# Will this change to a Trainium2 kernel pass its check?

The kernel runs 3 model parts in a row (bertb, ebf, cerebras) on the 8 cores of one Trainium2 chip. It is written with Tile and Bass and kept as a source tree under src/, which a build step joins into one file. The check builds it, runs it in the instruction-level simulator with the race detector on, and compares the outputs with a reference. The source before the change passes.

## The change

~~~diff
--- a/src/bertb/attend_order.py
+++ b/src/bertb/attend_order.py
@@ -1,7 +1,6 @@
 from src.bertb import attend, project
 from src.bertb.attend import CHUNKS, N_KEY
 from src.bertb.config import SEG0, T
-from src.common import tables
 PIECES = [(c, u, piece) for c in range(len(CHUNKS)) for u in range(len(attend.units(c))) for piece in range(3)]
 EARLY = 18
 VALUES = [(c, i) for c in range(3) for i in range(project.CHUNKS[c][1] // 128)]
@@ -26,7 +25,6 @@
     nc.tensor.wait_ge(s.act, n.act)
     nc.tensor.wait_ge(s.dve, n.dve)
     nc.tensor.wait_ge(s.pool, 12)
-    tables.load(k, tables.LOG_EXP)
     nc.scalar.wait_ge(s.pe, n.pe)
     nc.vector.wait_ge(s.pe, n.pe)
     for edge in (slice(SEG0 - 4, SEG0), slice(T, T + 8)):
--- a/src/bertb/load.py
+++ b/src/bertb/load.py
@@ -2,13 +2,13 @@
 from src.bertb.config import D, SEG0, SEGS, WIN
 from src.bertb.plan import B_DOWN, B_O, PE_OUT
 def first(k):
-    load(k, k.nc.sync, 0, ("x0", "wk"))
-    load(k, k.nc.scalar, 1, ("x1", "wk", "wq", "x3", "wv"))
+    load(k, k.nc.sync, 0, ("x1", "wk"))
+    load(k, k.nc.scalar, 1, ("x0", "wk", "wq", "x2", "wv"))
     k.nc.sync.wait_ge(k.s.dve, 1)
     for i, name in enumerate("kqv"):
         b = bass.AP(k.ins[f"bertb_b_{name}"], 0, [[192, 1], [1, 192]])
         k.nc.sync.dma_start(out=k.t["rows0"][0:1, 192 * i : 192 * i + 192], in_=b).then_inc(k.s.first["row"], 16)
-    load(k, k.nc.sync, 0, ("wq", "x2", "x4", "wv"))
+    load(k, k.nc.sync, 0, ("wq", "x3", "x4", "wv"))
 def load(k, engine, half, names):
     tiles = k.ins["bertb_x"][:, :].rearrange("(t p) d -> p t d", p=128)
     for name in names:
--- a/src/bertb/plan.py
+++ b/src/bertb/plan.py
@@ -21,6 +21,7 @@
         ("gm_bm", [120, 2, D], BF16, 70208),
         ("pm", [128, 12], F32, 73280),
         ("nm", [128, 16], BF16, 73344),
+        ("bkq", [128, 3], F32, 73376),
         ("y0a", [128, 384], BF16, 73568),
         ("y0b", [120, D], BF16, 75104),
     ]
@@ -41,7 +42,7 @@
         ("tmp1", [120, D], F32, 29952),
     ]
     return A.table(arena, A.WORK, A.END, first + over_xs + ffn)
-PE_PROJECT, PE_ATTEND, PE_VEC, PE_OUT, PE_NORM, PE_UP, PE_DOWN, PE_END = 1, 17, 20, 23, 25, 29, 53, 58
+PE_PROJECT, PE_ATTEND, PE_VEC, PE_OUT, PE_NORM, PE_UP, PE_DOWN, PE_END = 1, 18, 21, 24, 26, 30, 54, 59
 ATT = {"sc": 48, "mx": 48, "nm": 16, "rw": 16, "rc": 5, "st": 50, "ex": 50, "av": 50, "mv": 5}
 B_KQV, B_O, B_DOWN = 0, 576, 1344
 def units(ins):
--- a/src/bertb/project.py
+++ b/src/bertb/project.py
@@ -1,10 +1,12 @@
 from concourse import bass
 from src.bertb.config import HALF, HEAD, SEG0, T
 from src.bertb.plan import B_KQV, PE_ATTEND
-from src.common.mm import accumulate
-from src.common.types import ACT, ALU
+from src.common import tables
+from src.common.mm import accumulate, warm
+from src.common.tally import Tally
+from src.common.types import ACT, ALU, U32
 CHUNKS = ((0, 512), (512, 512), (1024, 256))
-SELECT = 8
+ON_ACT = (1, 3, 5, 7)
 def frames(k, n):
     nc, s, t = k.nc, k.s, k.t
     nc.gpsimd.wait_ge(s.pool, n.pool)
@@ -17,67 +19,79 @@
     for name in ("ka", "kb"):
         nc.gpsimd.memset(t[name][64:65, :], 1.0).then_inc(s.pool, 1)
     return n._replace(pool=n.pool + 8)
-def select(k, n):
-    nc, s, par = k.nc, k.s, k.t["par"]
-    rows = k.t["rows0"][0:1, B_KQV : B_KQV + 576].rearrange("p (i c) -> p i c", i=3)
-    nc.vector.wait_ge(s.first["row"], 48)
-    nc.vector.wait_ge(s.dve, n.dve)
-    for i, (w, p) in enumerate([(rows, 1)] + [(k.t["wkqv"][:, i], 128) for i in range(3)]):
-        if i:
-            nc.vector.wait_ge(s.first["w" + "kqv"[i - 1]], 32)
-        nc.vector.tensor_scalar(w[:, :, 0:64], w[:, :, 0:64], par[0:p, 1:2], None, ALU.mult).then_inc(s.dve, 1)
-        nc.vector.wait_ge(s.dve, n.dve + 2 * i + 1)
-        nc.vector.scalar_tensor_tensor(w[:, :, 0:64], w[:, :, 128:192], par[0:p, 0:1], w[:, :, 0:64], ALU.mult, ALU.add).then_inc(s.dve, 1)
-def transposes(k, n, lo, hi):
-    nc, s, t = k.nc, k.s, k.t
-    for i in range(lo, hi):
-        bank = i % 4
-        nc.tensor.wait_ge(s.first[f"x{i // 2}"], 16)
-        if i >= 4:
-            nc.tensor.wait_ge(s.act if i % 2 else s.dve, (n.act if i % 2 else n.dve) + evacs(i - 4))
-        for c in range(6):
-            op = nc.tensor.transpose(k.arena.bank16(bank, 128, 128, 128 * c), t["xs"][:, i, 128 * c : 128 * c + 128], t["ident"][:])
-        op.then_inc(s.pe, 1)
-        src = k.arena.bank16(bank, 128, 768).rearrange("p (c q) -> p c q", c=6)
-        dst = t["xT"][:, :, 128 * i : 128 * i + 128]
-        pe = n.pe + i + 2 * (i // 4) + 1
-        if i % 2:
-            nc.scalar.wait_ge(s.pe, pe)
-            nc.scalar.copy(dst, src).then_inc(s.act, 1)
-        else:
-            nc.vector.wait_ge(s.pe, pe)
-            nc.vector.tensor_copy(dst, src).then_inc(s.dve, 1)
-def evacs(i):
-    return i // 2 + 1 + 2 * (i // 4) + (SELECT if i % 2 == 0 and i >= 4 else 0)
-def chunk(k, n, c):
-    nc, s, t = k.nc, k.s, k.t
+def emit(k, n):
+    y = Tally(k, n)
+    tables.load(k, tables.LOG_EXP)
+    k.nc.tensor.wait_ge(k.s.pool, 4)
+    warm(k, 6, 5)
+    tiles = {}
+    for i in range(4):
+        tile(k, y, tiles, i)
+    heads = {"row": select(k, y, k.t["rows0"][0:1, B_KQV : B_KQV + 576].rearrange("p (i c) -> p i c", i=3), ("row", 48))}
+    heads["k"] = select(k, y, k.t["wkqv"][:, 0], ("wk", 32))
+    biases(k, y, heads["row"])
+    heads["q"] = select(k, y, k.t["wkqv"][:, 1], ("wq", 32))
+    chunk(k, y, tiles, 0, 0, heads["k"])
+    chunk(k, y, tiles, 0, 1, heads["q"])
+    for i in range(4, 10):
+        tile(k, y, tiles, i)
+    chunk(k, y, tiles, 1, 0)
+    select(k, y, k.t["wkqv"][:, 2], ("wv", 32))
+    chunk(k, y, tiles, 1, 1)
+    chunk(k, y, tiles, 2, 0)
+    chunk(k, y, tiles, 2, 1)
+    assert y.n.pe == PE_ATTEND
+    return y.n
+def select(k, y, w, arrived):
+    rows, i, _ = w.shape
+    k.nc.vector.wait_ge(k.s.first[arrived[0]], arrived[1])
+    mask = k.t["par"][0:rows, 0:1].bitcast(U32).unsqueeze(1).broadcast_to([rows, i, 64])
+    y.wait(k.nc.vector, ("dve", y.n.dve))
+    return y.up("dve", k.nc.vector.copy_predicated(w[:, :, 0:64], mask, w[:, :, 128:192]))
+def biases(k, y, row):
+    nc, t = k.nc, k.t
+    y.wait(nc.tensor, row)
+    for j in range(2):
+        op = nc.tensor.matmul(
+            k.arena.bank(7, 128, 1, j), t["rows0"][:, B_KQV + 192 * j : B_KQV + 192 * j + 128], t["ones"][:, 0:1], start=True, stop=True
+        )
+    y.wait(nc.vector, y.up("pe", op))
+    y.up("dve", nc.vector.tensor_copy(t["bkq"][:, 0:2], k.arena.bank(7, 128, 2)))
+    y.up("dve", nc.vector.tensor_scalar(t["bkq"][:, 2:3], k.arena.bank(7, 128, 1, 1), 0.125, None, ALU.mult))
+def tile(k, y, tiles, i):
+    nc, t = k.nc, k.t
+    bank = i % 4
+    nc.tensor.wait_ge(k.s.first[f"x{i // 2}"], 16)
+    if i >= 4:
+        y.wait(nc.tensor, tiles[i - 4])
+    for c in range(6):
+        op = nc.tensor.transpose(k.arena.bank16(bank, 128, 128, 128 * c), t["xs"][:, i, 128 * c : 128 * c + 128], t["ident"][:])
+    there = y.up("pe", op)
+    src = k.arena.bank16(bank, 128, 768).rearrange("p (c q) -> p c q", c=6)
+    dst = t["xT"][:, :, 128 * i : 128 * i + 128]
+    if i in ON_ACT:
+        y.wait(nc.scalar, there)
+        tiles[i] = y.up("act", nc.scalar.copy(dst, src))
+    else:
+        y.wait(nc.vector, there)
+        tiles[i] = y.up("dve", nc.vector.tensor_copy(dst, src))
+def chunk(k, y, tiles, c, j, weights=None):
+    nc, t = k.nc, k.t
     lo, size = CHUNKS[c]
-    done = min(4 * c + 4, 10)
-    for j in range(2):
-        g = 2 * c + j
-        if c == 0:
-            nc.tensor.wait_ge(s.dve, n.dve + 2 + 4 + 2 * j)
-        if j == 0:
-            nc.tensor.wait_ge(s.act, n.act + done // 2 + g)
-            nc.tensor.wait_ge(s.dve, n.dve + done // 2 + g + (SELECT if c else 0))
-        ps = k.arena.bank(4 + g % 4, 128, size)
-        accumulate(nc, ps, [(t["wkqv"][:, j, i, 0:128], t["xT"][:, i, lo : lo + size]) for i in range(6)], stop=False)
-        bias = t["rows0"][:, B_KQV + 192 * j : B_KQV + 192 * j + 128]
-        accumulate(nc, ps, [(bias, t["ones"][:, 0:size])], start=False).then_inc(s.pe, 1)
-        nc.vector.wait_ge(s.pe, n.pe + done + g + 1)
-        nc.scalar.wait_ge(s.pe, n.pe + done + g + 1)
-        a, b = (t["ka"], t["kb"]) if j == 0 else (t["qa"], t["qbn"])
-        scale = 0.125 if j else 1.0
-        nc.vector.tensor_scalar(a[0:64, lo : lo + size], ps[0:64], scale, None, ALU.mult).then_inc(s.dve, 1)
-        nc.scalar.activation(out=b[0:64, lo : lo + size], in_=ps[64:128], func=ACT.Copy, scale=scale).then_inc(s.act, 1)
-def emit(k, n):
-    k.nc.tensor.wait_ge(k.s.pool, 4)
-    for c in range(3):
-        transposes(k, n, 4 * c, min(4 * c + 4, 10))
-        if c == 0:
-            select(k, n._replace(dve=n.dve + 2))
-        chunk(k, n, c)
-    return n._replace(pe=n.pe + 16, act=n.act + 11, dve=n.dve + 11 + SELECT)
+    g = 2 * c + j
+    y.wait(nc.tensor, *[tiles[i] for i in range(lo // 128, (lo + size) // 128)], *([weights] if weights else []))
+    if g >= 4:
+        y.wait(nc.tensor, *tiles["out"][g - 4])
+    ps = k.arena.bank(4 + g % 4, 128, size)
+    there = y.up("pe", accumulate(nc, ps, [(t["wkqv"][:, j, i, 0:128], t["xT"][:, i, lo : lo + size]) for i in range(6)]))
+    y.wait(nc.vector, there)
+    y.wait(nc.scalar, there)
+    bias, a, b = t["bkq"], (t["ka"], t["qa"])[j][0:64, lo : lo + size], (t["kb"], t["qbn"])[j][0:64, lo : lo + size]
+    second = (0.125, ALU.mult) if j else (None, ALU.bypass)
+    out = [y.up("dve", nc.vector.tensor_scalar(a, ps[0:64], bias[0:64, j : j + 1], second[0], ALU.add, second[1]))]
+    scale = 0.125 if j else 1.0
+    out.append(y.up("act", nc.scalar.activation(out=b, in_=ps[64:128], func=ACT.Identity, bias=bias[64:128, 2 * j : 2 * j + 1], scale=scale)))
+    tiles.setdefault("out", []).append(out)
 def values(k, n, c, i):
     nc, s, t = k.nc, k.s, k.t
     lo, size = CHUNKS[c]
--- /dev/null
+++ b/src/common/tally.py
@@ -0,0 +1,16 @@
+class Tally:
+    def __init__(self, k, n):
+        self.s, self.n = k.s, n
+    def up(self, name, op):
+        self.n = self.n._replace(**{name: getattr(self.n, name) + 1})
+        op.then_inc(getattr(self.s, name), 1)
+        return name, getattr(self.n, name)
+    def wait(self, engine, *marks):
+        last = {}
+        for name, count in marks:
+            last[name] = max(count, last.get(name, 0))
+        for name, count in last.items():
+            engine.wait_ge(getattr(self.s, name), count)
+    def sem(self, mark):
+        return getattr(self.s, mark[0]), mark[1]
+
~~~

## Review

The change moves tile loads between queues, adds tile bkq at offset 73376, rewrites select, tile and chunk in src/bertb/project.py, and moves tables.load. What does the old src/bertb/project.py look like?

~~~text
$ cat -n src/bertb/project.py | sed -n '1,80p'
1	from concourse import bass
2	from src.bertb.config import HALF, HEAD, SEG0, T
3	from src.bertb.plan import B_KQV, PE_ATTEND
4	from src.common.mm import accumulate
5	from src.common.types import ACT, ALU
6	CHUNKS = ((0, 512), (512, 512), (1024, 256))
7	SELECT = 8
8	def frames(k, n):
9	    nc, s, t = k.nc, k.s, k.t
10	    nc.gpsimd.wait_ge(s.pool, n.pool)
11	    for name in ("qa", "ka", "kb", "qb"):
12	        nc.gpsimd.memset(t[name][64:128, :], 0.0).then_inc(s.pool, 1)
13	    nc.gpsimd.wait_ge(s.pool, n.pool + 4)
14	    for head in range(2):
15	        nc.gpsimd.memset(t["vab"][:, :, head, HEAD:], 1.0).then_inc(s.pool, 1)
16	    nc.gpsimd.wait_ge(s.pool, n.pool + 6)
17	    for name in ("ka", "kb"):
18	        nc.gpsimd.memset(t[name][64:65, :], 1.0).then_inc(s.pool, 1)
19	    return n._replace(pool=n.pool + 8)
20	def select(k, n):
21	    nc, s, par = k.nc, k.s, k.t["par"]
22	    rows = k.t["rows0"][0:1, B_KQV : B_KQV + 576].rearrange("p (i c) -> p i c", i=3)
23	    nc.vector.wait_ge(s.first["row"], 48)
24	    nc.vector.wait_ge(s.dve, n.dve)
25	    for i, (w, p) in enumerate([(rows, 1)] + [(k.t["wkqv"][:, i], 128) for i in range(3)]):
26	        if i:
27	            nc.vector.wait_ge(s.first["w" + "kqv"[i - 1]], 32)
28	        nc.vector.tensor_scalar(w[:, :, 0:64], w[:, :, 0:64], par[0:p, 1:2], None, ALU.mult).then_inc(s.dve, 1)
29	        nc.vector.wait_ge(s.dve, n.dve + 2 * i + 1)
30	        nc.vector.scalar_tensor_tensor(w[:, :, 0:64], w[:, :, 128:192], par[0:p, 0:1], w[:, :, 0:64], ALU.mult, ALU.add).then_inc(s.dve, 1)
31	def transposes(k, n, lo, hi):
32	    nc, s, t = k.nc, k.s, k.t
33	    for i in range(lo, hi):
34	        bank = i % 4
35	        nc.tensor.wait_ge(s.first[f"x{i // 2}"], 16)
36	        if i >= 4:
37	            nc.tensor.wait_ge(s.act if i % 2 else s.dve, (n.act if i % 2 else n.dve) + evacs(i - 4))
38	        for c in range(6):
39	            op = nc.tensor.transpose(k.arena.bank16(bank, 128, 128, 128 * c), t["xs"][:, i, 128 * c : 128 * c + 128], t["ident"][:])
40	        op.then_inc(s.pe, 1)
41	        src = k.arena.bank16(bank, 128, 768).rearrange("p (c q) -> p c q", c=6)
42	        dst = t["xT"][:, :, 128 * i : 128 * i + 128]
43	        pe = n.pe + i + 2 * (i // 4) + 1
44	        if i % 2:
45	            nc.scalar.wait_ge(s.pe, pe)
46	            nc.scalar.copy(dst, src).then_inc(s.act, 1)
47	        else:
48	            nc.vector.wait_ge(s.pe, pe)
49	            nc.vector.tensor_copy(dst, src).then_inc(s.dve, 1)
50	def evacs(i):
51	    return i // 2 + 1 + 2 * (i // 4) + (SELECT if i % 2 == 0 and i >= 4 else 0)
52	def chunk(k, n, c):
53	    nc, s, t = k.nc, k.s, k.t
54	    lo, size = CHUNKS[c]
55	    done = min(4 * c + 4, 10)
56	    for j in range(2):
57	        g = 2 * c + j
58	        if c == 0:
59	            nc.tensor.wait_ge(s.dve, n.dve + 2 + 4 + 2 * j)
60	        if j == 0:
61	            nc.tensor.wait_ge(s.act, n.act + done // 2 + g)
62	            nc.tensor.wait_ge(s.dve, n.dve + done // 2 + g + (SELECT if c else 0))
63	        ps = k.arena.bank(4 + g % 4, 128, size)
64	        accumulate(nc, ps, [(t["wkqv"][:, j, i, 0:128], t["xT"][:, i, lo : lo + size]) for i in range(6)], stop=False)
65	        bias = t["rows0"][:, B_KQV + 192 * j : B_KQV + 192 * j + 128]
66	        accumulate(nc, ps, [(bias, t["ones"][:, 0:size])], start=False).then_inc(s.pe, 1)
67	        nc.vector.wait_ge(s.pe, n.pe + done + g + 1)
68	        nc.scalar.wait_ge(s.pe, n.pe + done + g + 1)
69	        a, b = (t["ka"], t["kb"]) if j == 0 else (t["qa"], t["qbn"])
70	        scale = 0.125 if j else 1.0
71	        nc.vector.tensor_scalar(a[0:64, lo : lo + size], ps[0:64], scale, None, ALU.mult).then_inc(s.dve, 1)
72	        nc.scalar.activation(out=b[0:64, lo : lo + size], in_=ps[64:128], func=ACT.Copy, scale=scale).then_inc(s.act, 1)
73	def emit(k, n):
74	    k.nc.tensor.wait_ge(k.s.pool, 4)
75	    for c in range(3):
76	        transposes(k, n, 4 * c, min(4 * c + 4, 10))
77	        if c == 0:
78	            select(k, n._replace(dve=n.dve + 2))
79	        chunk(k, n, c)
80	    return n._replace(pe=n.pe + 16, act=n.act + 11, dve=n.dve + 11 + SELECT)
~~~

This read asks where src/bertb/plan.py places each tile and which neighbours bkq at 73376 has.

~~~text
$ cat -n src/bertb/plan.py | sed -n '1,75p'
1	from concourse import bass
2	from src.bertb.config import D, HALF, LOC, T, WIDE
3	from src.common import arena as A
4	from src.common.stream import Unit, by_chunks
5	from src.common.types import BF16, F32
6	PAD = T + 8
7	def tensors(arena):
8	    first = [
9	        ("xs", [128, 10, D], BF16, 0),
10	        ("xT", [128, 6, PAD], BF16, 15360),
11	        ("wkqv", [128, 3, 6, 192], BF16, 30816),
12	        ("ka", [128, T], BF16, 42336),
13	        ("kb", [128, T], BF16, 44896),
14	        ("qa", [128, T], BF16, 47456),
15	        ("qbn", [64, PAD], BF16, 50016),
16	        ("qb", [128, 8 * HALF], BF16, 52608),
17	        ("vab", [128, 10, 2, 128], BF16, 54080),
18	        ("recv", [128, 8, WIDE], BF16, 59200),
19	        ("rows0", [128, 2112], BF16, 62272),
20	        ("own", [120, 2, D], BF16, 67136),
21	        ("gm_bm", [120, 2, D], BF16, 70208),
22	        ("pm", [128, 12], F32, 73280),
23	        ("nm", [128, 16], BF16, 73344),
24	        ("y0a", [128, 384], BF16, 73568),
25	        ("y0b", [120, D], BF16, 75104),
26	    ]
27	    over_xs = [
28	        ("pt", [128, 4, 512], BF16, 0),
29	        ("mixa", [64, PAD], BF16, 4096),
30	        ("send", [128, 8, LOC], BF16, 6688),
31	        ("rinv", [64, 512], F32, 9632),
32	        ("kept", [64, 2, 480], F32, 11680),
33	    ]
34	    ffn = [
35	        ("zhat0", [128, 384], BF16, 15392),
36	        ("zhat1", [120, D], BF16, 16896),
37	        ("x1T", [128, 6, WIDE], BF16, 18432),
38	        ("hidT", [128, 24, WIDE], BF16, 20736),
39	        ("tmp0", [128, 384], F32, 15392),
40	        ("gm_bm0", [128, 2, 384], BF16, 33024),
41	        ("tmp1", [120, D], F32, 29952),
42	    ]
43	    return A.table(arena, A.WORK, A.END, first + over_xs + ffn)
44	PE_PROJECT, PE_ATTEND, PE_VEC, PE_OUT, PE_NORM, PE_UP, PE_DOWN, PE_END = 1, 17, 20, 23, 25, 29, 53, 58
45	ATT = {"sc": 48, "mx": 48, "nm": 16, "rw": 16, "rc": 5, "st": 50, "ex": 50, "av": 50, "mv": 5}
46	B_KQV, B_O, B_DOWN = 0, 576, 1344
47	def units(ins):
48	    wo, up, down = ins["bertb_w_o"], ins["bertb_w_up"], ins["bertb_w_down"]
49	    lo, hi = slice(0, 64), slice(64, 128)
50	    out = []
51	    for h in range(2):
52	        a = bass.AP(wo, 128 * h * D, [[D, 64], [192 * D, 4], [1, D]])
53	        b = bass.AP(wo, 64 * D, [[D, 64], [192 * D, 4], [1, D]])
54	        out.append(Unit(f"bertb_wo{h}", [128, 4, D], [(lo, a), (hi, b)], PE_NORM))
55	    for b in range(4):
56	        src = up[:, 768 * b : 768 * b + 768].rearrange("(k p) n -> p k n", p=128)
57	        out.append(Unit(f"bertb_up{b}", [128, 6, 768], by_chunks(src, 3), PE_UP + 6 * b + 6))
58	    for b in range(4):
59	        src = down[768 * b : 768 * b + 768, :].rearrange("(k p) n -> p k n", p=128)
60	        out.append(Unit(f"bertb_down{b}", [128, 6, D], by_chunks(src, 3), PE_DOWN + b + 2))
61	    return out
~~~

The first two reads gave the old project.py code and the plan: nm at 73344 holds 16 BF16 values, 32 bytes, ending at 73376, and bkq takes 12 bytes to 73388, before y0a at 73568. Open hazards: par and rows0 readiness, bank 7, warm's bank and sources, table state, retimed x loads, PE count 18. How does src/bertb/load.py fill these tiles?

~~~text
$ cat -n src/bertb/load.py | sed -n '1,70p'
1	from concourse import bass
2	from src.bertb.config import D, SEG0, SEGS, WIN
3	from src.bertb.plan import B_DOWN, B_O, PE_OUT
4	def first(k):
5	    load(k, k.nc.sync, 0, ("x0", "wk"))
6	    load(k, k.nc.scalar, 1, ("x1", "wk", "wq", "x3", "wv"))
7	    k.nc.sync.wait_ge(k.s.dve, 1)
8	    for i, name in enumerate("kqv"):
9	        b = bass.AP(k.ins[f"bertb_b_{name}"], 0, [[192, 1], [1, 192]])
10	        k.nc.sync.dma_start(out=k.t["rows0"][0:1, 192 * i : 192 * i + 192], in_=b).then_inc(k.s.first["row"], 16)
11	    load(k, k.nc.sync, 0, ("wq", "x2", "x4", "wv"))
12	def load(k, engine, half, names):
13	    tiles = k.ins["bertb_x"][:, :].rearrange("(t p) d -> p t d", p=128)
14	    for name in names:
15	        if name[0] == "x":
16	            part = slice(2 * int(name[1]), 2 * int(name[1]) + 2)
17	            out, src = k.t["xs"][:, part, :], tiles[:, part, :]
18	        else:
19	            part = slice(3 * half, 3 * half + 3)
20	            w = k.ins[f"bertb_w_{name[1]}"][:, :].rearrange("(k p) n -> p k n", p=128)
21	            out, src = k.t["wkqv"][:, "kqv".index(name[1]), part], w[:, part]
22	        engine.dma_start(out=out, in_=src).then_inc(k.s.first[name], 16)
23	def rows_sync(k):
24	    nc, s = k.nc, k.s
25	    for col, name in ((B_O, "bertb_b_o"), (B_DOWN, "bertb_b_down")):
26	        nc.sync.dma_start(out=k.t["rows0"][0:1, col : col + D], in_=bass.AP(k.ins[name], 0, [[D, 1], [1, D]])).then_inc(s.first["rows0"], 16)
27	    for i, name in enumerate(("bertb_g_m", "bertb_b_m")):
28	        nc.sync.dma_start(out=k.t["gm_bm"][:, i, :], in_=bass.AP(k.ins[name], 0, [[0, 120], [1, D]])).then_inc(s.first["bcast"], 16)
29	def late_sync(k):
30	    nc, s = k.nc, k.s
31	    nc.sync.wait_ge(s.pe, PE_OUT)
32	    for i, name in enumerate(("bertb_g_m", "bertb_b_m")):
33	        for b in range(2):
34	            src = bass.AP(k.ins[name], 384 * b, [[0, 64], [1, 384]])
35	            nc.sync.dma_start(out=k.t["gm_bm0"][64 * b : 64 * b + 64, i, :], in_=src).then_inc(s.first["bcast0"], 16)
36	def own_sync(k, pid):
37	    nc, s, x, own, pad = k.nc, k.s, k.ins["bertb_x"], k.t["own"], k.dram["xpad"]
38	    last = SEG0 + 256 * (SEGS - 1) - 4
39	    nc.sync.dma_start(out=pad[0:260, :], in_=x[last : last + 260, :]).then_inc(s.first["xpad"], 16)
40	    nc.sync.dma_start(out=pad[260:264, :], in_=x[0:4, :]).then_inc(s.first["xpad"], 16)
41	    nc.sync.dma_start(out=own[0:64, 0, :], in_=x[bass.ds(pid * 64, 64), :]).then_inc(s.first["own"], 16)
42	    for g in range(2):
43	        nc.sync.dma_start(out=own[WIN * g : WIN * g + WIN, 1, :], in_=x[bass.ds(pid * 32 + (SEG0 + 256 * g - 4), WIN), :]).then_inc(s.first["own"], 16)
44	    nc.sync.wait_ge(s.first["xpad"], 32)
45	    nc.sync.dma_start(out=own[2 * WIN : 3 * WIN, 1, :], in_=pad[bass.ds(pid * 32, WIN), :]).then_inc(s.first["own"], 16)
~~~

The plan read also showed PE_ATTEND 17 and later PE marks. This search asks where warm, tables.load, par, project.emit and the PE marks are used across the source.

~~~text
$ grep -rnE 'def warm|warm\(|tables\.load|"par"|"ones"|project\.|PE_PROJECT|PE_ATTEND|evacs|SELECT|def accumulate|"ident"|bertb.*emit\(' src
src/ebf/norm_in.py:9:    norm.stats(nc, s, n.dve, n.pool, halves(x), t["stat"], LOC, 16, EPS, t["par"], shift=False)
src/ebf/norm_in.py:11:    warm(k, 5, 8)
src/ebf/norm_in.py:13:    transpose.to_psum(nc, s, k.arena, t["xhat"], t["ident"], LOC, (0, 1))
src/ebf/hand.py:13:    norm.stats(nc, s, n.dve, n.pool, halves(x), t["stat"], m, 0, EPS, t["par"], shift=False)
src/ebf/hand.py:21:        op = nc.tensor.transpose(k.arena.bank16(0, 128, m, m * c), t["xhat3"][:, 128 * c : 128 * c + 128], t["ident"][0:m, 0:m])
src/ebf/hand.py:23:    warm(k, 2, 7)
src/ebf/mlp.py:11:    norm.stats(nc, s, n.dve, n.pool, x, t["stat"], OWN, 0, EPS, t["par"], shift=False)
src/ebf/mlp.py:19:    transpose.to_psum(nc, s, k.arena, t["xhat2"], t["ident"], OWN, (0, 1))
src/ebf/mlp.py:46:        accumulate(nc, ps, [(t["ident"][0:OWN, :], t["x2"][:, part])], stop=False)
src/ebf/mlp.py:47:        accumulate(nc, ps, [(t["ones"][:, 0:128], t["rows1"][:, B_DOWN + 384 * b : B_DOWN + 384 * b + 384])], start=False, stop=False)
src/ebf/project.py:47:    accumulate(nc, ps, [(t["ones"][:, 0:128], t["rows1"][:, B_V + 384 * b : B_V + 384 * b + 384])], stop=False)
src/ebf/merge.py:14:        op = nc.tensor.transpose(k.arena.bank16(c // 3, 128, LOC, LOC * (c % 3)), t["mixn"][0:LOC, 128 * c : 128 * c + 128], t["ident"][0:LOC, 0:LOC])
src/ebf/merge.py:41:        nc.vector.tensor_scalar(t["pairT"][:, :, edge], t["pairT"][:, :, edge], t["par"][:, side : side + 1], None, ALU.mult).then_inc(s.dve, 1)
src/ebf/merge.py:51:        accumulate(nc, ps, [(t["ones"][:, 0:128], t["rows1"][:, B_MERGE + 384 * b : B_MERGE + 384 * b + 384])], start=False, stop=False)
src/ebf/merge.py:65:    tables.load(k, tables.SILU)
src/ebf/gate.py:32:    ones = k.t["ones"][:, 0:128]
src/ebf/gate.py:48:    accumulate(nc, var, [(t["sq"][:, c, :], t["ones"][:, 0:1]) for c in range(12)]).then_inc(s.pe, 1)
src/ebf/gate.py:52:    nc.gpsimd.tensor_tensor(t["var_g"][:, 1:2], t["var_g"][:, 0:1], t["par"][0:LOC, 4:5], ALU.pow).then_inc(s.pool, 1)
src/ebf/gate.py:54:    nc.vector.tensor_scalar(t["diag_g"][:], t["ident"][0:LOC, 0:LOC], t["var_g"][:, 1:2], None, ALU.mult).then_inc(s.dve, 1)
src/ebf/gate.py:75:        nc.vector.tensor_scalar(t["uT"][:, :, edge], t["uT"][:, :, edge], t["par"][:, side : side + 1], None, ALU.mult).then_inc(s.dve, 1)
src/ebf/plan.py:12:PE_ATTEND = PE_SCALE + 1
src/ebf/plan.py:13:PE_PROJECT = PE_ATTEND + 6
src/ebf/plan.py:14:PE_MERGE = PE_PROJECT + 9
src/ebf/plan.py:70:        return Unit(f"ebf_bias{b}", [LOC, 6, D], parts[0:2], PE_ATTEND + 2 + 4 * b, parts[2])
src/ebf/plan.py:80:        out.append(Unit(f"ebf_out{b}", [128, 6, D], by_chunks(rows("out", D * b, D * b + D), 3), PE_PROJECT + 3))
src/ebf/taps.py:20:    k.nc.gpsimd.tensor_copy(k.t["sel"][:, 0:OWN].rearrange("p (g q) -> p g q", g=3), own(k.t["ident"][0:LOC, 0:LOC])).then_inc(k.s.pool, 1)
src/ebf/taps.py:36:        eye = t["ident"][:].unsqueeze(1).broadcast_to(shape)
src/ebf/attend.py:43:        op = nc.tensor.transpose(k.arena.bank16(4 + h % 2, 128, 128, 128 * g), t["prob"][:, h % 2, 128 * g : 128 * g + 128], t["ident"][:])
src/ebf/attend.py:68:    tables.load(k, tables.LOG_EXP)
src/schedule.py:62:    n = project.frames(k, n)
src/schedule.py:63:    n = project.emit(k, n)
src/schedule.py:64:    n = project.half_of_b(k, n)
src/schedule.py:74:    n = vec.transpose(nc, s, n, k.arena, t["vec_rows"], t["ident"], t["vec"], 4)
src/schedule.py:76:    stream.load(nc, s, [u for u in k.u.values() if 0 < u.after <= ebf_plan.PE_PROJECT])
src/schedule.py:90:    n = ebf_project.keys_values(k, n)
src/schedule.py:91:    ebf_project.send(k, n)
src/schedule.py:96:    n = ebf_project.queries(k, n)
src/schedule.py:106:    stream.load(k.nc, k.s, [u for u in k.u.values() if u.after > ebf_plan.PE_PROJECT])
src/schedule.py:132:    n = cer_project.emit(k, n)
src/common/mm.py:1:def accumulate(nc, out, pairs, start=True, stop=True, after=None):
(106 lines in all)
~~~

The search showed src/schedule.py lines 62 to 64 calling frames, emit and half_of_b; the load.py read showed sync waiting for dve 1 before row loads. What does src/schedule.py run before and after project.emit?

~~~text
$ cat -n src/schedule.py | sed -n '20,95p'
20	from src.ebf import plan as ebf_plan
21	from src.ebf import project as ebf_project
22	def run(tc, ins, outs):
23	    nc = tc.nc
24	    with ExitStack() as stack:
25	        arena = A.Arena(nc, stack)
26	        t = consts.tensors(arena) | bertb_plan.tensors(arena) | ebf_plan.tensors(arena)
27	        early, late = t | cer_plan.early(arena), cer_plan.tensors(arena)
28	        t = early | late
29	        shapes = {"y0": [1280, 768], "y1": [768, 768], "y1_all": [256, 768], "xpad": [264, 768], "pbpad": [12, ebf_plan.PB]}
30	        dram = {name: nc.dram_tensor(f"{name}_rows", shape, BF16) for name, shape in shapes.items()}
31	        k = Kernel(nc, sems.alloc(tc), t, {}, arena, ins, dram)
32	        d0, d1 = k.s.done
33	        first = [x[:] for x in early.values()] + [arena.psum[:]] + [dram[x][:] for x in ("y1", "y1_all", "xpad", "pbpad")]
34	        with tc.tile_critical(name="bertb_ebf", done={(d0, 1): [dram["y0"][:]], (d0, 2): first}):
35	            first_loads(k)
36	            pid = nc.sync.partition_id()
37	            k.u.update(stream.place(arena, bertb_plan.units(ins) + ebf_plan.units(ins, dram["pbpad"], pid) + cer_plan.units(ins, pid)))
38	            first += [u.tensor[:] for u in k.u.values()]
39	            n = bertb(k, pid)
40	            n = ebf(k, n, pid)
41	        store(nc, tc, pid, [(outs[0][:, :], dram["y0"][:, :])])
42	        last = [x[:] for name, x in late.items() if name != "y2_all0"] + [t[name][:] for name in cer_plan.FROM_BEFORE]
43	        last += [u.tensor[:] for u in k.u.values() if u.name.startswith("cerebras")] + [arena.psum[:], dram["y1_all"][:]]
44	        with tc.tile_critical(name="cerebras", done={(d1, 1): [dram["y1"][:]], (d1, 2): [t["y2_all0"][:]], (d1, 3): last}):
45	            cerebras(k, n, pid)
46	        pairs = [(outs[2][128 * i : 128 * i + 128, :], t[f"y2_all{i}"][:]) for i in range(2)]
47	        store(nc, tc, pid, [(outs[1][:, :], dram["y1"][:, :])] + pairs)
48	def first_loads(k):
49	    consts.load_id(k.nc, k.s, k.t)
50	    load.first(k)
51	def bertb(k, pid):
52	    nc, s, t = k.nc, k.s, k.t
53	    n = consts.emit(nc, s, Counts(), k.arena, t)
54	    early = [u for u in k.u.values() if not u.after]
55	    stream.load(nc, s, early[:6])
56	    load.rows_sync(k)
57	    load.own_sync(k, pid)
58	    stream.load(nc, s, early[6:])
59	    vec.load(nc, s, k.ins, t["vec_rows"])
60	    cer_load.columns(k, pid)
61	    ebf_load.position_bias(k)
62	    n = project.frames(k, n)
63	    n = project.emit(k, n)
64	    n = project.half_of_b(k, n)
65	    n = attend_order.emit(k, n)
66	    n = ffn.pads(k, n)
67	    n = mix.send_segs(k, n)
68	    n = mix.send_rest(k, n)
69	    padded = n.pool
70	    n = ffn.zero_rows(k, n)
71	    load.late_sync(k)
72	    ebf_load.rows(k, n.pool)
73	    ffn.residual(k)
74	    n = vec.transpose(nc, s, n, k.arena, t["vec_rows"], t["ident"], t["vec"], 4)
75	    n = ffn.project(k, n, padded)
76	    stream.load(nc, s, [u for u in k.u.values() if 0 < u.after <= ebf_plan.PE_PROJECT])
77	    projected = n.pe
78	    n = norms.norm_a(k, n)
79	    exchange.grant(k, "kv_free", pe=projected)
80	    normed = n.dve
81	    n = taps.gate(k, n)
82	    n = taps.merge(k, n)
83	    before_up = n
84	    ffn.up(k, n, normed)
85	    n = ffn.down(k, before_up)
86	    n = norms.norm_m1(k, n, bertb_plan.PE_DOWN + 1)
87	    return taps.select(k, n)
88	def ebf(k, n, pid):
89	    n = norm_in.emit(k, n)
90	    n = ebf_project.keys_values(k, n)
91	    ebf_project.send(k, n)
92	    n = taps.prob_rows(k, n)
93	    n = norms.norm_m0(k, n, bertb_plan.PE_END)
94	    exchange.grant(k, "hand_free", dve=n.dve)
95	    n = gate.up(k, n)
~~~

The search across the source was cut at 40 of 106 lines, so warm and par definitions were not shown in full. This asks for the mm helpers in src/common.

~~~text
$ grep -rnE 'def |LOG_EXP|SILU|par|wait_ge|then_inc|matmul|memset|InstLoad|bank\(|bank16|WORK|END' src/common
src/common/mm.py:1:def accumulate(nc, out, pairs, start=True, stop=True, after=None):
src/common/mm.py:3:        op = nc.tensor.matmul(out, lhsT, rhs, start=start and i == 0, stop=stop and i == len(pairs) - 1)
src/common/mm.py:7:def warm(k, bank, n):
src/common/mm.py:9:        k.nc.tensor.matmul(k.arena.bank(bank, 128, 512), k.t["ident"][:], k.t["ones"][:], start=True, stop=True)
src/common/mm.py:10:def pair(arena, bank, m):
src/common/mm.py:11:    return arena.bank(bank, m, 1024).rearrange("p (b x) -> p b x", b=2)[:, :, 0:384]
src/common/mm.py:12:def halves(ap):
src/common/mm.py:14:def cols(vec, first, n):
src/common/transpose.py:2:def to_psum(nc, s, arena, x, ident, m, banks):
src/common/transpose.py:4:        op = nc.tensor.transpose(arena.bank16(banks[k // 3], 128, m, m * (k % 3)), x[0:m, 128 * k : 128 * k + 128], ident[0:m, 0:m])
src/common/transpose.py:6:            op.then_inc(s.pe, 1)
src/common/transpose.py:7:def out_dve(nc, s, arena, outs, gain, bias, m, bank):
src/common/transpose.py:9:        nc.vector.tensor_scalar(outs[k], arena.bank16(bank, 128, m, m * k), gain[k], bias[k], ALU.mult, ALU.add).then_inc(s.dve, 1)
src/common/transpose.py:10:def out_act(nc, s, arena, outs, gain, bias, m, bank):
src/common/transpose.py:12:        nc.scalar.activation(out=outs[k], in_=arena.bank16(bank, 128, m, m * (k - 3)), func=ACT.Identity, bias=bias[k], scale=gain[k]).then_inc(s.act, 1)
src/common/norm.py:4:def stats(nc, s, dve, pool, x, stat, m, base, eps, par, shift=True):
src/common/norm.py:7:        nc.vector.bn_stats(out=st[:, i, :], in_=x[:, i, :]).then_inc(s.dve, 1)
src/common/norm.py:8:    nc.vector.wait_ge(s.dve, dve + 2)
src/common/norm.py:9:    nc.vector.bn_aggr(out=stat[0:m, base + MEAN : base + VAR + 1], in_=st).then_inc(s.dve, 1)
src/common/norm.py:10:    rstd(nc, s, dve + 3, pool, stat, m, base, eps, par)
src/common/norm.py:13:def rstd(nc, s, dve, pool, stat, m, base, eps, par):
src/common/norm.py:15:    nc.gpsimd.wait_ge(s.dve, dve)
src/common/norm.py:16:    nc.gpsimd.tensor_scalar(col(VAR), col(VAR), eps, None, ALU.add).then_inc(s.pool, 1)
src/common/norm.py:17:    nc.gpsimd.wait_ge(s.pool, pool + 1)
src/common/norm.py:18:    nc.gpsimd.tensor_tensor(col(RSTD), col(VAR), par[0:m, 4:5], ALU.pow).then_inc(s.pool, 1)
src/common/norm.py:19:def shift_op(nc, s, pool, stat, m, base):
src/common/norm.py:21:    nc.gpsimd.wait_ge(s.pool, pool)
src/common/norm.py:22:    nc.gpsimd.tensor_scalar(col(SHIFT), col(MEAN), col(RSTD), -1.0, ALU.mult, ALU.mult).then_inc(s.pool, 1)
src/common/norm.py:23:def apply(nc, s, dve, pool, out, x, stat, m, base):
src/common/norm.py:25:    nc.vector.wait_ge(s.dve, dve)
src/common/norm.py:26:    nc.vector.wait_ge(s.pool, pool)
src/common/norm.py:27:    nc.vector.tensor_scalar(out, x, col(MEAN), col(RSTD), ALU.subtract, ALU.mult).then_inc(s.dve, 1)
src/common/norm.py:28:def normalize(nc, s, out, x, stat, m, base):
src/common/norm.py:30:    nc.scalar.activation(out=out, in_=x, func=ACT.Identity, bias=col(SHIFT), scale=col(RSTD)).then_inc(s.act, 1)
src/common/arena.py:9:WORK = DIAG + DIAG_BYTES
src/common/arena.py:10:END = 229344
src/common/arena.py:13:    def __init__(self, nc, stack):
src/common/arena.py:15:        stack.enter_context(nc.sbuf_tensor("slab", [128, END - BASE], U8))
src/common/arena.py:18:    def place(self, name, shape, dtype, offset):
src/common/arena.py:21:    def bank(self, b, rows, cols, lo=0, row0=0):
(122 lines in all)
~~~

src/common/mm.py line 1 was shown as the home of accumulate. This read asks what warm does there: its bank, its operand tiles, and whether it increments a semaphore.

~~~text
$ cat -n src/common/mm.py | sed -n '1,30p'
1	def accumulate(nc, out, pairs, start=True, stop=True, after=None):
2	    for i, (lhsT, rhs) in enumerate(pairs):
3	        op = nc.tensor.matmul(out, lhsT, rhs, start=start and i == 0, stop=stop and i == len(pairs) - 1)
4	        if after and i == 0:
5	            op.wait_op(after[0], after[1], "sem-ge")
6	    return op
7	def warm(k, bank, n):
8	    for _ in range(n):
9	        k.nc.tensor.matmul(k.arena.bank(bank, 128, 512), k.t["ident"][:], k.t["ones"][:], start=True, stop=True)
10	def pair(arena, bank, m):
11	    return arena.bank(bank, m, 1024).rearrange("p (b x) -> p b x", b=2)[:, :, 0:384]
12	def halves(ap):
13	    return ap.rearrange("p (b x) -> p b x", b=2)
14	def cols(vec, first, n):
15	    return [vec[:, first + i : first + i + 1] for i in range(n)]
~~~

schedule.py shows consts.load_id and consts.emit first, then streams, frames, project.emit, half_of_b, attend_order. mm.py shows warm reading ident and ones into its bank with no increment. What do the constants do: who fills ident, ones, par and rows0, in what increments of pool and dve, and are the par columns exact zeros and ones?

~~~text
$ grep -rnE '^.*$' src/common/consts.py
1:from concourse import bass
2:from src.common import arena as A
3:from src.common.types import ALU, BF16, F32, U32
4:def tensors(arena):
5:    return A.table(
6:        arena, A.CONST, A.DIAG,
7:        [
8:            ("ident", [128, 128], BF16, 0),
9:            ("flip", [128, 128], BF16, 256),
10:            ("ones", [128, 512], BF16, 512),
11:            ("vec", [128, 384], F32, 1536),
12:            ("vec_rows", [128, 3, 128], BF16, 3072),
13:            ("par", [128, 8], F32, 3840),
14:            ("pid", [128, 1], U32, 3872),
15:            ("id_row", [128, 2], BF16, 3904),
16:            ("bit", [128, 1], U32, 3936),
17:            ("stat", [128, 32], F32, 3968),
18:        ],
19:    )
20:def load_id(nc, s, t):
21:    nc.sync.dma_start(out=t["pid"][0:1], in_=bass.AP(nc.partition_id_tensor, 0, [[1, 1], [1, 1]])).then_inc(s.first["pid"], 16)
22:def emit(nc, s, n, arena, t):
23:    nc.vector.memset(t["rows0"][:], 0.0).then_inc(s.dve, 1)
24:    nc.vector.memset(t["vec_rows"][:], 0.0).then_inc(s.dve, 1)
25:    nc.vector.memset(t["ones"][:], 1.0).then_inc(s.dve, 1)
26:    nc.vector.memset(t["par"][:, 4:5], -0.5).then_inc(s.dve, 1)
27:    nc.gpsimd.memset(t["ident"][:], 0.0).then_inc(s.pool, 1)
28:    nc.gpsimd.memset(t["flip"][:], 0.0).then_inc(s.pool, 1)
29:    nc.gpsimd.wait_ge(s.pool, n.pool + 2)
30:    for name, base, step, width in (("ident", 0, -1, 128), ("flip", -119, 1, 128)):
31:        nc.gpsimd.affine_select(
32:            out=t[name][:], in_=t[name][:], compare_op=ALU.not_equal, fill=1.0, base=base, pattern=[[step, width]], channel_multiplier=1
33:        ).then_inc(s.pool, 1)
34:    par, row, bit = t["par"], t["id_row"], t["bit"]
35:    nc.vector.wait_ge(s.first["pid"], 16)
36:    nc.vector.tensor_copy(row[0:1, 0:1], t["pid"][0:1]).then_inc(s.dve, 1)
37:    nc.vector.tensor_scalar(bit[0:1], t["pid"][0:1], 1, None, ALU.bitwise_and).then_inc(s.dve, 1)
38:    nc.vector.wait_ge(s.dve, n.dve + 6)
39:    nc.vector.tensor_copy(row[0:1, 1:2], bit[0:1]).then_inc(s.dve, 1)
40:    nc.tensor.wait_ge(s.dve, n.dve + 7)
(48 lines in all)
~~~

This read asks what values and half_of_b wait on.

~~~text
$ cat -n src/bertb/project.py | sed -n '81,130p'
81	def values(k, n, c, i):
82	    nc, s, t = k.nc, k.s, k.t
83	    lo, size = CHUNKS[c]
84	    tiles = size // 128
85	    free = (s.act, n.act + 1) if c == 2 and i == 0 else None
86	    ps, first = k.arena.bank(4 + c % 2, 128, 128, 128 * i), lo + 128 * i
87	    accumulate(nc, ps, [(t["xT"][:, j, first : first + 128], t["wkqv"][:, 2, j, 0:128]) for j in range(6)], stop=False, after=free)
88	    op = accumulate(nc, ps, [(t["ones"][:, 0:128], t["rows0"][:, B_KQV + 384 : B_KQV + 512])], start=False)
89	    if i == tiles - 1:
90	        op.then_inc(s.pe, 1)
91	        nc.scalar.wait_ge(s.pe, n.pe + c + 1)
92	        v = k.arena.bank(4 + c % 2, 128, size).rearrange("p (i h c) -> p i h c", i=tiles, h=2)
93	        nc.scalar.copy(t["vab"][:, 4 * c : 4 * c + tiles, :, 0:HEAD], v).then_inc(s.act, 1)
94	def half_of_b(k, n):
95	    nc, s, par = k.nc, k.s, k.t["par"]
96	    nc.gpsimd.wait_ge(s.pool, n.pool)
97	    nc.gpsimd.memset(k.t["qbn"][:, T:], 0.0).then_inc(s.pool, 1)
98	    nc.gpsimd.wait_ge(s.act, n.act)
99	    nc.gpsimd.wait_ge(s.pe, PE_ATTEND)
100	    nc.gpsimd.wait_ge(s.pool, n.pool + 1)
101	    tokens = k.t["qbn"][:, 0:SEG0].rearrange("p (r q) -> p r q", r=8)
102	    halves = k.t["qb"][0:64, :], k.t["send"][0:64].rearrange("p r q -> p (r q)")[:, 0 : 8 * HALF]
103	    for half, out in enumerate(halves):
104	        keep = par[0:64, 1 - half : 2 - half]
105	        first = out[:, 0:256].rearrange("p (r q) -> p r q", r=8)
106	        nc.gpsimd.tensor_scalar(first, tokens[:, :, 32 * half : 32 * half + 32], keep, None, ALU.mult).then_inc(s.pool, 1)
107	        segs = out[:, 256:].rearrange("p (w q) -> p w q", w=24)
108	        nc.gpsimd.tensor_scalar(segs, windows(k.t["qbn"], SEG0 - 4 + 20 * half, 20), keep, None, ALU.mult).then_inc(s.pool, 1)
109	    nc.gpsimd.wait_ge(s.pool, n.pool + 5)
110	    nc.gpsimd.tensor_tensor(halves[0], halves[0], halves[1], ALU.add).then_inc(s.pool, 1)
111	    return n._replace(pool=n.pool + 6)
112	def windows(tensor, first, width):
113	    rows, cols = tensor.shape
114	    return bass.AP(tensor, first, [[cols, rows], [32, 24], [1, width]])
~~~

This read asks which waits src/bertb/attend_order.py sets after projection, now that tables.load has left it.

~~~text
$ cat -n src/bertb/attend_order.py | sed -n '1,70p'
1	from src.bertb import attend, project
2	from src.bertb.attend import CHUNKS, N_KEY
3	from src.bertb.config import SEG0, T
4	from src.common import tables
5	PIECES = [(c, u, piece) for c in range(len(CHUNKS)) for u in range(len(attend.units(c))) for piece in range(3)]
6	EARLY = 18
7	VALUES = [(c, i) for c in range(3) for i in range(project.CHUNKS[c][1] // 128)]
8	def step(j):
9	    if j < 29:
10	        return (j - EARLY) * 10 // 11
11	    if j < 37:
12	        return 10 + (j - 29) * 10 // 8
13	    return j - 17 if j < 42 else 26 + (j - 42) * 3 // 2
14	def ahead(c, i):
15	    out = [(attend.score, *PIECES[j]) for j in range(EARLY, len(PIECES)) if step(j) == N_KEY * c + i]
16	    if i in (5, 6) and c + 1 < len(CHUNKS):
17	        u = len(attend.units(c + 1))
18	        out += [(attend.turn, c + 1, j) for j in range(u) if (j == u - 1) == (i == 6)]
19	    return out
20	def run(k, item):
21	    item[0](k, *item[1:])
22	    if item[0] is attend.score and item[3] == 2:
23	        attend.negate(k, *item[1:3])
24	def emit(k, n):
25	    nc, s = k.nc, k.s
26	    nc.tensor.wait_ge(s.act, n.act)
27	    nc.tensor.wait_ge(s.dve, n.dve)
28	    nc.tensor.wait_ge(s.pool, 12)
29	    tables.load(k, tables.LOG_EXP)
30	    nc.scalar.wait_ge(s.pe, n.pe)
31	    nc.vector.wait_ge(s.pe, n.pe)
32	    for edge in (slice(SEG0 - 4, SEG0), slice(T, T + 8)):
33	        nc.vector.memset(k.t["mixa"][:, edge], 0.0)
34	    for j, piece in enumerate(PIECES[:EARLY]):
35	        run(k, (attend.score, *piece))
36	        if j % 2:
37	            project.values(k, n, *VALUES[j // 2])
38	    project.values(k, n, *VALUES[-1])
39	    for u in range(4):
40	        attend.turn(k, 0, u)
41	    attend.row_copy(k, 0)
42	    nc.tensor.wait_ge(s.act, n.act + 3)
43	    n = n._replace(pe=n.pe + 3, act=n.act + 3)
44	    for e in range(3):
45	        attend.turned(k, e)
46	    for c in range(len(CHUNKS)):
47	        for i in range(N_KEY):
48	            attend.exponential(k, c, i)
49	            if i == 1 and c:
50	                attend.log_sum(k, n, c - 1)
51	            if i == 3 and c:
52	                attend.inverse(k, n, c - 1)
53	                attend.mix(k, n, c - 1)
54	            for item in ahead(c, i):
55	                if item == (attend.score, 2, 0, 0):
56	                    nc.tensor.wait_ge(s.pool, n.pool)
57	                run(k, item)
58	            if i == 6 and c + 1 < len(CHUNKS):
59	                attend.row_copy(k, c + 1)
60	            attend.product(k, c, i)
61	            if N_KEY * c + i + 3 < N_KEY * len(CHUNKS):
62	                attend.turned(k, N_KEY * c + i + 3)
63	    attend.log_sum(k, n, c)
64	    attend.inverse(k, n, c)
65	    attend.mix(k, n, c)
66	    return n._replace(act=n.act + 2 * len(CHUNKS), dve=n.dve + 4)
~~~

consts.py lines 22 to 40 give dve memsets, ident on pool and id_row; its last lines were cut, so the par question stays open. attend_order waits act, dve, pool 12, then pe. Which bank holds the id product, what writes par columns 0 and 1, what does the LOG_EXP set name, and where are PE marks or counts fixed?

~~~text
$ grep -rnE 'id_row|par\[:|consts.py|\(par|"par"\]\[|row\[|LOG_EXP =|SILU =|LoadAct|load_act|act_func|def load\(k, |PE_END|PE_SCALE =|copy_predicated|PE_(ATTEND|VEC) *[,)+]|arena\.bank\([0-9], (128|2|8), [0-9]\)|return n\._replace\(pe=n\.pe \+ 1, |return Counts|bertb_plan import|Counts\(' src
src/ebf/mlp.py:61:    return n._replace(pe=n.pe + 1, dve=n.dve + 1, act=n.act + 1)
src/ebf/merge.py:41:        nc.vector.tensor_scalar(t["pairT"][:, :, edge], t["pairT"][:, :, edge], t["par"][:, side : side + 1], None, ALU.mult).then_inc(s.dve, 1)
src/ebf/gate.py:52:    nc.gpsimd.tensor_tensor(t["var_g"][:, 1:2], t["var_g"][:, 0:1], t["par"][0:LOC, 4:5], ALU.pow).then_inc(s.pool, 1)
src/ebf/gate.py:62:    return n._replace(pe=n.pe + 1, dve=n.dve + 1)
src/ebf/gate.py:75:        nc.vector.tensor_scalar(t["uT"][:, :, edge], t["uT"][:, :, edge], t["par"][:, side : side + 1], None, ALU.mult).then_inc(s.dve, 1)
src/ebf/plan.py:7:PE_NORM = before.PE_END
src/ebf/plan.py:11:PE_SCALE = PE_QUERIES + 6
src/ebf/plan.py:13:PE_PROJECT = PE_ATTEND + 6
src/ebf/plan.py:19:PE_END = PE_HAND + 2
src/ebf/plan.py:70:        return Unit(f"ebf_bias{b}", [LOC, 6, D], parts[0:2], PE_ATTEND + 2 + 4 * b, parts[2])
src/schedule.py:53:    n = consts.emit(nc, s, Counts(), k.arena, t)
src/schedule.py:93:    n = norms.norm_m0(k, n, bertb_plan.PE_END)
src/common/tables.py:1:LOG_EXP = "natural_log_exp_and_others"
src/common/tables.py:3:SILU = "silu_and_others"
src/common/tables.py:4:def load(k, name):
src/common/tables.py:5:    k.nc.scalar.preload_act_table_set(name)
src/common/consts.py:15:            ("id_row", [128, 2], BF16, 3904),
src/common/consts.py:26:    nc.vector.memset(t["par"][:, 4:5], -0.5).then_inc(s.dve, 1)
src/common/consts.py:34:    par, row, bit = t["par"], t["id_row"], t["bit"]
src/common/consts.py:36:    nc.vector.tensor_copy(row[0:1, 0:1], t["pid"][0:1]).then_inc(s.dve, 1)
src/common/consts.py:39:    nc.vector.tensor_copy(row[0:1, 1:2], bit[0:1]).then_inc(s.dve, 1)
src/common/consts.py:41:    index = arena.bank(7, 128, 2)
src/common/consts.py:42:    nc.tensor.matmul(index, t["ones"][0:1, 0:128], row[0:1, :], start=True, stop=True).then_inc(s.pe, 1)
src/common/consts.py:44:    nc.vector.tensor_copy(par[:, 0:1], index[:, 1:2]).then_inc(s.dve, 1)
src/common/consts.py:45:    nc.vector.tensor_scalar(par[:, 1:2], index[:, 1:2], -1.0, 1.0, ALU.mult, ALU.add).then_inc(s.dve, 1)
src/common/consts.py:46:    nc.vector.tensor_scalar(par[:, 2:3], index[:, 0:1], 0.5, None, ALU.is_gt).then_inc(s.dve, 1)
src/common/consts.py:47:    nc.vector.tensor_scalar(par[:, 3:4], index[:, 0:1], 6.5, None, ALU.is_lt).then_inc(s.dve, 1)
src/common/consts.py:48:    return n._replace(pe=n.pe + 1, pool=n.pool + 4, dve=n.dve + 11)
src/common/types.py:10:class Counts(NamedTuple):
src/cerebras/mlp.py:105:    return n._replace(pe=n.pe + 1, dve=n.dve + 1, act=n.act + 1)
src/cerebras/project.py:32:    nc.vector.tensor_scalar(t["qb2"][:], t["qb_raw"][:, 0:128], t["par"][:, 1:2], None, ALU.mult).then_inc(s.dve, 1)
src/cerebras/project.py:34:    nc.vector.scalar_tensor_tensor(t["qb2"][:], t["qb_raw"][:, 128:256], t["par"][:, 0:1], t["qb2"][:], ALU.mult, ALU.add).then_inc(s.dve, 1)
src/cerebras/plan.py:7:PE_PROJECT = before.PE_END
src/cerebras/plan.py:9:PE_OUT = PE_ATTEND + 9
src/cerebras/plan.py:12:PE_END = PE_SUM + 2
src/cerebras/fold.py:23:    return n._replace(pe=n.pe + 1, dve=n.dve + 1)
src/cerebras/fold.py:34:    return n._replace(pe=n.pe + 1, dve=n.dve + 1)
src/cerebras/load.py:32:    nc.vector.tensor_scalar(mask[:, 2, :], mask[:, 0, :], par[:, 1:2], None, ALU.mult).then_inc(s.dve, 1)
src/cerebras/load.py:34:    nc.vector.scalar_tensor_tensor(mask[:, 2, :], mask[:, 1, :], par[:, 0:1], mask[:, 2, :], ALU.mult, ALU.add).then_inc(s.dve, 1)
src/bertb/project.py:99:    nc.gpsimd.wait_ge(s.pe, PE_ATTEND)
(44 lines in all)
~~~

This search asks how lib defines copy_predicated and its mask rules.

~~~text
$ grep -rnE 'def copy_predicated|[Cc]opy_?[Pp]redicated.*(mask|dtype|assert|raise)|mask.*(nonzero|non-zero|dtype|bitcast)|mask\.(shape|dtype)' lib/concourse
(library or docs, not printed)
~~~

The search before it showed index in bank 7 and par column 0 as the parity bit; copy_predicated's mask rules stay open, as do the ebf plan's inner marks. Working the counts of chunk(0, 0) leaves the ACT read of bkq unordered with DVE's write. Does the check report that pair?

## Verdict

1. The change replaces the bias matmul in each chunk by a bkq tile, which DVE writes in biases and both DVE and ACT read in chunk. Before, project.py lines 65 and 66 added the bias on PE, after the wait for select at line 59.
2. With n.dve the count after frames, DVE marks are: tile 0 +1, tile 2 +2, row select +3, k select +4, the two bkq writes +5 and +6, q select +7.
3. chunk(0, 0) makes PE wait for tiles 0 to 3 and the k select: DVE +4. ACT waits only for that PE mark, then reads bkq[64:128, 0:1]. Nothing makes PE or ACT wait for +5. DVE's own read is covered by the q select's wait for +6; chunk(0, 1) waits for +7. This hazard likely fires.
4. Memory: nm ends at 73344 + 32 = 73376, bkq ends at 73388, y0a starts at 73568. This point is closed.
5. Bank 7: consts.py lines 41 to 47 read it before DVE +3, for which biases waits. warm uses bank 6 and follows pool 4 and the DVE wait at consts.py line 40. This point is closed.
6. PE count: 1 + 10 tiles + 1 bias + 6 chunks = 18, as PE_ATTEND. This point is closed.
7. par column 0 is the parity bit, so the mask value is sound. The simulator's mask rules and the table set's contents were not read and stay open, weighed as less likely.
8. Each x load keeps its own semaphore, awaited in tile. The most weight lies on step 3.

Forecast: data race.

## The check

~~~text
tile_stack_bertb_ebf_cerebras.py: 49 modules, 2191 lines
E   concourse.bass_interp.WorkerRaceCondition: Worker process crashed during simulation: 1 (exit code 1), 2 (exit code 1), 3 (exit code 1), 4 (exit code 1), 5 (exit code 1), 6 (exit code 1), 7 (exit code 1), 8 (exit code 1)
E   Worker 1 raised bass_rust.RaceCondition: Single-core race (core 0)
E   READ(timed_kernel/bkq_119) without proper synchronization with prior op WRITE(timed_kernel/bkq_119) which is DVE instruction #16, but this READ is only synchronized with DVE instructions through #15.
E   Prior Instruction I-411 : DVE TensorCopy wait:S[pe]>=6 out=[dt.float32@timed_kernel/bkq_119_set:[[3, 128], [1, 2]]] in=[dt.float32@psum_set+3584:[[4096, 128], [1, 2]]]  update:S[dve]++1 layer=timed_kernel
E   Current Instruction I-427 : ACT Activation wait:S[pe]>=7 out=[dt.bfloat16@timed_kernel/kb_108_set:[[1280, 64], [1, 512]]] in=[dt.float32@psum_set+264192:[[4096, 64], [1, 512]], dt.float32@timed_kernel/bkq_119_set+192:[[3, 64], [1, 1]], 1, 0] func=ActivationFunctionType.Identity  update:S[act]++1 layer=timed_kernel
E   Prior WRITE AP: PhysicalAccessPattern(ap=[[3, 128], [1, 2]], offset=0, dtype=dt.float32, dynamic_ap_info=None, memref='timed_kernel/bkq_119', memsetref='timed_kernel/bkq_119_set', shape_register=None, bass_ap=None)
E   Current READ AP: PhysicalAccessPattern(ap=[[3, 64], [1, 1]], offset=192, dtype=dt.float32, dynamic_ap_info=None, memref='timed_kernel/bkq_119', memsetref='timed_kernel/bkq_119_set', shape_register=None, bass_ap=None)
E   Shadow view of prior WRITE:110
E   Shadow view of current READ:135
E   Prior Instruction Traceback:
E     File "test_sim_stack_bertb_ebf_cerebras.py", line 1161, in test_tile_stack_bertb_ebf_cerebras
E       _rtest()
E     File "test_sim_stack_bertb_ebf_cerebras.py", line 867, in test_tile_stack_bertb_ebf_cerebras
E       _ret = tile_stack_bertb_ebf_cerebras_kernel(tc, ins, outs)
E     File "src/main.py:15, in tile_stack_bertb_ebf_cerebras_kernel
E       schedule__run(tc, ins, outs)
E     File "src/schedule.py:39, in schedule__run
E       n = schedule__bertb(k, pid)
E     File "src/schedule.py:63, in schedule__bertb
E       n = bertb_project__emit(k, n)
E     File "src/bertb/project.py:32, in bertb_project__emit
E       bertb_project__biases(k, y, heads["row"])
E     File "src/bertb/project.py:59, in bertb_project__biases
E       y.up("dve", nc.vector.tensor_copy(t["bkq"][:, 0:2], k.arena.bank(7, 128, 2)))
E   Current Instruction Traceback:
E     File "test_sim_stack_bertb_ebf_cerebras.py", line 1161, in test_tile_stack_bertb_ebf_cerebras
E       _rtest()
E     File "test_sim_stack_bertb_ebf_cerebras.py", line 867, in test_tile_stack_bertb_ebf_cerebras
E       _ret = tile_stack_bertb_ebf_cerebras_kernel(tc, ins, outs)
E     File "src/main.py:15, in tile_stack_bertb_ebf_cerebras_kernel
E       schedule__run(tc, ins, outs)
E     File "src/schedule.py:39, in schedule__run
E       n = schedule__bertb(k, pid)
E     File "src/schedule.py:63, in schedule__bertb
E       n = bertb_project__emit(k, n)
E     File "src/bertb/project.py:34, in bertb_project__emit
E       bertb_project__chunk(k, y, tiles, 0, 0, heads["k"])
E     File "src/bertb/project.py:93, in bertb_project__chunk
E       out.append(y.up("act", nc.scalar.activation(out=b, in_=ps[64:128], func=common_types__ACT.Identity, bias=bias[64:128, 2 * j : 2 * j + 1], scale=scale)))
E   caused by RuntimeError: in instruction I-427: OpDebugInfo(OpDebugInfoData { op_name: None, tensorizer_id: None, filename: Some("tile_stack_bertb_ebf_cerebras.py"), lineno: Some(458), bass_funcname: Some("bertb_project__chunk"), kernel_name: Some("test_tile_stack_bertb_ebf_cerebras:timed_kernel"), 
E   (The other workers' errors are in this exception's `raised`, and on stderr.)
1 failed
~~~

## Finding the cause

The check reported the pair in chunk(k, y, tiles, 0, 0, ...). Does a wait on ACT for the last bkq write let the kernel pass?

The message names a data race on bkq: DVE TensorCopy I-411 (src/bertb/project.py line 59, in biases) writes columns 0 and 1 as DVE #16, and ACT Activation I-427 (line 93, in chunk) reads column 0 with DVE known only through #15. After n.dve the marks are tile 0 +1, tile 2 +2, row select +3, k select +4, TensorCopy +5, scaled bias +6, q select +7. For chunk 0, j 0, PE waits for the tiles and the k select, so for +4, and ACT waits for that PE mark alone. DVE could still be at +5. The change set this off with the bkq tile and the bias operand in chunk; before, PE added the bias from rows0. The patch returns the mark of the last bkq write and makes ACT wait for it once.

~~~diff
--- a/src/bertb/project.py
+++ b/src/bertb/project.py
@@ -29,7 +29,7 @@
         tile(k, y, tiles, i)
     heads = {"row": select(k, y, k.t["rows0"][0:1, B_KQV : B_KQV + 576].rearrange("p (i c) -> p i c", i=3), ("row", 48))}
     heads["k"] = select(k, y, k.t["wkqv"][:, 0], ("wk", 32))
-    biases(k, y, heads["row"])
+    y.wait(k.nc.scalar, biases(k, y, heads["row"]))
     heads["q"] = select(k, y, k.t["wkqv"][:, 1], ("wq", 32))
     chunk(k, y, tiles, 0, 0, heads["k"])
     chunk(k, y, tiles, 0, 1, heads["q"])
@@ -57,7 +57,7 @@
         )
     y.wait(nc.vector, y.up("pe", op))
     y.up("dve", nc.vector.tensor_copy(t["bkq"][:, 0:2], k.arena.bank(7, 128, 2)))
-    y.up("dve", nc.vector.tensor_scalar(t["bkq"][:, 2:3], k.arena.bank(7, 128, 1, 1), 0.125, None, ALU.mult))
+    return y.up("dve", nc.vector.tensor_scalar(t["bkq"][:, 2:3], k.arena.bank(7, 128, 1, 1), 0.125, None, ALU.mult))
 def tile(k, y, tiles, i):
     nc, t = k.nc, k.t
     bank = i % 4
~~~

The race on bkq should disappear, since ACT waits for DVE +6 before the first biased Activation. No cycle arises: DVE reaches +6 through the PE bias matmul, which needs the row select and not ACT. The check likely passes; the mask rules of copy_predicated and the table set remain unread.

~~~text
tile_stack_bertb_ebf_cerebras.py: 49 modules, 2191 lines
Relative error of output 0 in the simulator: 3.541e-03
Relative error of output 1 in the simulator: 5.658e-03
Relative error of output 2 in the simulator: 6.468e-03
1 passed
~~~

The fix was run again with one part left out at a time (lines of the changed kernel):
- src/bertb/project.py:32: needed; without it: E   concourse.bass_interp.WorkerRaceCondition: Worker process crashed during simulation: 1 (exit code 1), 2 (exit code 1), 3 (exit code 1), 4 (exit code 1), 5 (exit code 1), 6 (exit code 1), 7 (exit c
- src/bertb/project.py:60: needed; without it: E   TypeError: cannot unpack non-iterable NoneType object

## Why

The change adds the tile bkq in src/bertb/plan.py, which DVE fills in biases and ACT reads as the bias operand in chunk. For chunk 0 with j 0, ACT waited for the PE mark alone, and PE had waited on s.dve only up to the k select, one mark before the TensorCopy that writes bkq columns 0 and 1. The check reported RaceCondition: the ACT read was synchronized with DVE through #15, and the write was #16. Making ACT wait for the mark of the last bkq write gave a pass; without that wait the workers crashed again, the printed line ending before it names a tile.

In these runs, an ACT read of bkq failed when the PE mark it waited for carried only an earlier DVE mark, and held once ACT waited for the last bkq write.

Read before the verdict: src/bertb/project.py:1-80, src/bertb/plan.py:1-75, src/bertb/load.py:1-70, src/schedule.py:20-95, src/common/mm.py:1-30, src/bertb/project.py:81-130, src/bertb/attend_order.py:1-70.
